# Will this change to a Trainium2 kernel pass its check?

The kernel runs 4 model parts in a row (aimv2, gmlpb, mamba370, rnnt) on the 8 cores of one Trainium2 chip. It is written with Tile and Bass and kept as a source tree under src/, which a build step joins into one file. The check builds it, runs it in the instruction-level simulator with the race detector on, and compares the outputs with a reference. The source before the change passes.

## The change

~~~diff
--- a/src/aimv2/attention.py
+++ b/src/aimv2/attention.py
@@ -1,8 +1,7 @@
 from src.aimv2.attend import Attend
 from src.aimv2.config import TILES
-from src.aimv2.loads import own_rows, qkv_weight
+from src.aimv2.loads import own_rows, qkv_weight, x_tile
 from src.aimv2.norm import Norm
-from src.aimv2.plan import XT
 from src.aimv2.qkv import gains, project, scale_weight, values
 from src.aimv2.scores import Scores
 from src.common import consts, vectors
@@ -12,7 +11,7 @@
 from src.common.lanes import Ring
 from src.common.section import behind, finished, section
 from src.gmlpb.position import permute
-EARLY = ("wp0", "wp1", "wo0", "wo1", "gate0")
+WEIGHTS = (3, 5, 9)
 PIECES = (0, 0, 0, 3, 3, 3, 3, 3, 4, 4)
 def attention(k):
     nc = k.nc
@@ -20,15 +19,14 @@
         norm = Norm(k, k.bank[0:2])
         nc.scalar.preload_act_table_set(LN_EXP)
         ready = consts.first(k)
-        norm.load(0)
-        ga, w = k.io[XT], k.io[XT + 1:]
-        ga.dma(nc.sync.dma_start(out=k["garows"][:], in_=k.ins["aimv2_g_a"].rearrange("(k p) -> k p", p=128)))
-        norm.load(1)
-        norm.load(2)
-        norm.load(3)
-        qkv_weight(k, 0, w[0])
-        norm.load(4)
-        qkv_weight(k, 1, w[1])
+        ga, w, own_lane, vector_lane = k.io[TILES], k.io[TILES + 1:TILES + 4], k.io[TILES + 4], k.io[TILES + 5]
+        for i in range(TILES):
+            x_tile(k, i)
+            if i == 0:
+                ga.dma(nc.sync.dma_start(out=k["garows"][:], in_=k.ins["aimv2_g_a"].rearrange("(k p) -> k p", p=128)))
+            if i in WEIGHTS:
+                qkv_weight(k, WEIGHTS.index(i), w[WEIGHTS.index(i)])
+        k.stream.issue("up4")
         k.pool.hold(nc.tensor, ready)
         k.pool.hold(nc.scalar, ready)
         view = gains(k, ga, k.bank[2])
@@ -36,15 +34,12 @@
         feed, scaled = Feed(), {}
         scores = Scores(k, k.bank[6:8], norm.copied)
         def between(i):
-            if i + XT in range(XT + 1, TILES + 1):
-                k.stream.issue(EARLY[i - 1])
             if i == 0:
                 flip_out(k, k["ga"][:].unsqueeze(1), *view)
             if i == 1:
                 scaled[0] = (k.dve, scale_weight(k, 0, w[0], nc.vector, k.dve))
             if i == 3:
                 scaled[1] = (k.dve, scale_weight(k, 1, w[1], nc.vector, k.dve))
-                qkv_weight(k, 2, w[2])
                 scaled[2] = (k.pool, scale_weight(k, 2, w[2], nc.gpsimd, k.pool))
                 feed.add(project(k, 0, 0, norm, k.bank[2], scaled[0]), project(k, 1, 0, norm, k.bank[3], scaled[1]))
             if i == 6:
@@ -56,10 +51,9 @@
                 scores.step()
         norm.run(between)
         consts.rest(k)
-        own = own_rows(k, k.io[XT + 4])
+        own = own_rows(k, own_lane)
         k.pool.hold(nc.gpsimd, k.pool(nc.gpsimd.memset(k["h0"][:], 0.0)))
-        rows = vectors.load(k, k.io[XT + 5])
-        k.stream.issue("up4")
+        rows = vectors.load(k, vector_lane)
         feed.add(project(k, 0, 2, norm, k.bank[2], scaled[0]), project(k, 1, 2, norm, k.bank[3], scaled[1]))
         for n in (0, 0, 1, 0, 0, 1) + (0,) * 8:
             feed.take()
@@ -77,7 +71,7 @@
         k.pe.hold(nc.gpsimd)
         permute(k)
         k.stream.issue("wzv")
-        attend.weights(0, 0)
+        attend.weights(0, 0, lambda j: scores.step(1, 1))
         for b in range(3):
             attend.weights(b, 1, lambda j: scores.step(j % 2, b + 1))
             if b:
@@ -87,12 +81,12 @@
             attend.products(b, 1, lambda r: scores.step(2, b + 1))
             attend.products(b, 2, lambda r: scores.step(1, b + 1))
             if b < 2:
-                attend.weights(b + 1, 0)
+                attend.weights(b + 1, 0, lambda j: scores.step(1, b + 2))
             attend.normalize(b)
         end = attend.place(2)
         finished(k, "send1a", (k.dve, placed))
         finished(k, "send1b", (k.dve, end))
-        finished(k, list(vectors.PLAN), (k.io[XT + 5], rows))
-        finished(k, ["xo_0", "xo_1", "gm_0", "gm_1"], (k.io[XT + 4], own))
+        finished(k, list(vectors.PLAN), (vector_lane, rows))
+        finished(k, ["xo_0", "xo_1", "gm_0", "gm_1"], (own_lane, own))
         behind(k)
 
--- a/src/aimv2/loads.py
+++ b/src/aimv2/loads.py
@@ -1,5 +1,4 @@
 import concourse.bass as bass
-from src.aimv2.plan import XT
 from src.common.dims import A, AB, ABC, B, C, D
 ALL = slice(None)
 def _cols(name, lo, n, k0=0, k1=1024):
@@ -14,7 +13,7 @@
 FIRST += [("gu5", [128, 2, 8, 256], _two(2560, 256))]
 DOWN = [[(f"down{n}{j}", [128, 8, 512], _down(n, j, cnt)) for j, cnt in enumerate((8, 8, 6))] for n in range(2)]
 def x_tile(k, i):
-    k.io[i % XT].dma(k.nc.sync.dma_start(out=k[f"xt{i % XT}"][:], in_=k.ins["aimv2_x"][128 * i:128 * i + 128, :]))
+    k.io[i].dma(k.nc.sync.dma_start(out=k[f"xt{i}"][:], in_=k.ins["aimv2_x"][128 * i:128 * i + 128, :]))
 def qkv_weight(k, i, lane):
     lane.dma(k.nc.sync.dma_start(out=k["wqkv"][:, :, i, :], in_=k.ins[f"aimv2_w_{'qkv'[i]}"].rearrange("(k p) n -> p k n", p=128)))
 def own_rows(k, lane):
--- a/src/aimv2/norm.py
+++ b/src/aimv2/norm.py
@@ -1,6 +1,5 @@
 from src.aimv2.config import TILES
-from src.aimv2.loads import x_tile
-from src.aimv2.plan import XN, XT
+from src.aimv2.plan import XN
 from src.common.dims import ACT, ALU
 from src.common.flips import flip, flip_out
 from src.common.norms import rstd
@@ -8,16 +7,11 @@
 ROOTS = ((0, 1), (1, 3), (3, 5), (5, 7), (7, 9), (9, 10))
 class Norm:
     def __init__(self, k, banks):
-        self.k, self.ready, self.freed, self.turned, self.banks = k, {}, {}, {}, banks
+        self.k, self.freed, self.turned, self.banks = k, {}, {}, banks
         self.drained, self.root, self.copied, self.squared = {}, {}, {}, 0
-    def load(self, i):
-        if i >= XT:
-            self.k.dve.hold(self.k.nc.sync, self.freed[i - XT])
-        x_tile(self.k, i)
-        self.ready[i] = self.k.io[i % XT].n
     def square(self, i):
-        k, nc, xt, st = self.k, self.k.nc, self.k[f"xt{i % XT}"], self.k["stats1"]
-        k.io[i % XT].hold(nc.scalar, self.ready[i])
+        k, nc, xt, st = self.k, self.k.nc, self.k[f"xt{i}"], self.k["stats1"]
+        k.io[i].hold(nc.scalar)
         k.act.hold(nc.scalar, self.squared)
         self.squared = k.act(nc.scalar.activation(k["junk"][:], xt[:], ACT.Square, scale=1 / 32, accum_out=st[:, 0, i:i + 1]))
         for lo, hi in ROOTS:
@@ -27,10 +21,10 @@
     def scale(self, i):
         k, nc = self.k, self.k.nc
         k.act.hold(nc.vector, self.root[i])
-        k.io[i % XT].hold(nc.vector, self.ready[i])
+        k.io[i].hold(nc.vector)
         if i >= XN:
             k.pe.hold(nc.vector, self.turned[i - XN])
-        self.freed[i] = k.dve(nc.vector.tensor_scalar(k[f"xn{i % XN}"][:], k[f"xt{i % XT}"][:], k["stats1"][:, 1, i:i + 1], None, ALU.mult))
+        self.freed[i] = k.dve(nc.vector.tensor_scalar(k[f"xn{i % XN}"][:], k[f"xt{i}"][:], k["stats1"][:, 1, i:i + 1], None, ALU.mult))
     def turn(self, i):
         k = self.k
         k.dve.hold(k.nc.tensor, self.freed[i])
@@ -55,8 +49,6 @@
                 self.square(i + 3)
             if i + 1 < TILES:
                 self.scale(i + 1)
-            if i + XT - 1 in range(XT, TILES):
-                self.load(i + XT - 1)
             self.turn(i)
             self.drain(i)
             between(i)
--- a/src/aimv2/plan.py
+++ b/src/aimv2/plan.py
@@ -1,8 +1,8 @@
-from src.aimv2.config import DIM, T
+from src.aimv2.config import DIM, T, TILES
 from src.common.arena import CONST, EXTRA, RECV
 from src.common.arena import WORK as W
 from src.common.dims import ABC, BF16, D, F32, OWN
-XT, XN, PT = 5, 4, 8
+XN, PT = 4, 8
 PLAN = {
     "hT": (W, [128, 8, T], BF16),
     "wqkv": (W + 20480, [128, 8, 3, 128], BF16),
@@ -13,8 +13,8 @@
     "ga": (W + 34400 + 256, [128, 8], F32),
     "stats1": (W + 34688, [128, 2, 16], F32),
     "junk": (W + 34816, [128, DIM], BF16),
-    **{f"xn{i}": (W + 38912 + 2048 * i, [128, DIM], BF16) for i in range(XN)},
-    **{f"xt{i}": (W + 47104 + 2048 * i, [128, DIM], BF16) for i in range(XT)},
+    **{f"xn{i}": (W + 36864 + 2048 * i, [128, DIM], BF16) for i in range(XN)},
+    **{f"xt{i}": (W + 45056 + 2048 * i, [128, DIM], BF16) for i in range(TILES)},
     **{f"pT{i}": (W + 38912 + 1024 * i, [128, 512], BF16) for i in range(PT)},
     "diag": (W + 47104, [128, 4, 128], BF16),
     "nmb0": (W + 48128, [128, 512], BF16),
--- a/src/common/kit.py
+++ b/src/common/kit.py
@@ -20,7 +20,7 @@
         self.kept, self.used = {}, None
         self.core = tc.nc.sync.partition_id()
         self.pe, self.act, self.dve, self.pool = self.engine_lanes = [Lane(tc, n) for n in ("pe", "act", "dve", "pool")]
-        self.io = [Lane(tc, f"io{i}") for i in range(11)]
+        self.io = [Lane(tc, f"io{i}") for i in range(16)]
         self.lanes = [*self.engine_lanes, *self.io]
         self.loose = set(self.io)
     def place(self, name, offset, shape, dtype=BF16):
--- a/src/gmlpb/dense_out.py
+++ b/src/gmlpb/dense_out.py
@@ -11,6 +11,9 @@
             tiles = slice(8 * h, 8 * h + 8)
             c = dve(nc.vector.tensor_tensor(prod[:, tiles], side[:, tiles], k["uT"][:, tiles], ALU.mult))
             dve.hold(nc.tensor, c)
+            if h == 0:
+                dve.hold(nc.sync, c)
+                k.stream.issue("rin0")
             k.stream.ready(nc.tensor, f"wout{h}")
             for u in range(8 * h, 8 * h + 8):
                 last = nc.tensor.matmul(k.bank[5][0:ABC, :], prod[:, u, :], k[f"wout{h}"][:, u % 8, :], start=u == 0, stop=False)
--- a/src/gmlpb/spatial.py
+++ b/src/gmlpb/spatial.py
@@ -7,13 +7,17 @@
     with section(k, "gmlpb_spatial"):
         recv, wposT, send, one = k["recv2"], k["wposT"], k["send3"], k["ones"]
         row = slice(64, 65)
-        copied = []
+        copied, started = [], False
         for q in range(2):
             for th in range(2):
                 ps = k.bank[2 * q + th]
                 for c in range(8):
                     nc.tensor.matmul(ps[0:ABC, 0:384], recv[:, c, TILE * q:TILE * q + TILE], wposT[:, c, 384 * th:384 * th + 384], start=c == 0, stop=False)
                 n = pe(nc.tensor.matmul(ps[0:ABC, 0:384], one[row, 0:ABC], k["brow"][row, 384 * th:384 * th + 384], start=False, stop=True))
+                if not started:
+                    started = True
+                    pe.hold(nc.sync, n)
+                    k.stream.issue("down12")
                 engine, lane = (nc.vector, k.dve) if th else (nc.scalar, k.act)
                 pe.hold(engine, n)
                 copy = engine.tensor_copy if th else engine.copy
--- a/src/mamba370/sequence.py
+++ b/src/mamba370/sequence.py
@@ -4,7 +4,7 @@
 from src.mamba370 import link
 from src.mamba370.mix import Mix
 from src.mamba370.project import Project, in_order
-from src.mamba370.steps import running_sum, step_sizes
+from src.mamba370.steps import running_sum, softplus, step_sizes
 EXP = "exp_and_others"
 def sequence(k):
     nc = k.nc
@@ -18,14 +18,15 @@
         k.stream.issue("mwo10")
         nc.scalar.preload_act_table_set(EXP)
         p.tile(2, nc.vector, k.dve)
+        ready = softplus(k, ready)
+        p.tile(3, nc.scalar, k.act)
+        p.tile(0, nc.vector, k.dve)
         mix = Mix(k, k.bank[5:7], running_sum(k, ready, k.bank[7], k.bank[0]))
-        p.tile(3, nc.vector, k.dve)
-        p.tile(0, nc.scalar, k.act)
-        mix.spread(0)
         p.conv(2)
         p.tile(1, nc.scalar, k.act)
+        mix.spread(0)
+        p.conv(3)
         mix.fade(0)
-        p.conv(3)
         mix.spread(1)
         p.conv(0)
         got, copied = link.links(k, [(k.dve, p.u[3]), (k.act, mix.rows), *p.evac.values()], [k.bank[1], k.bank[2], k.bank[0]])
--- a/src/mamba370/steps.py
+++ b/src/mamba370/steps.py
@@ -1,9 +1,10 @@
 from src.common.dims import ACT, ALU
 from src.mamba370.config import DT, T
+def wide(t):
+    return t.unsqueeze(1).to_broadcast([128, 4, 4])
 def step_sizes(k, bank):
     nc, pe, act, dve = k.nc, k.pe, k.act, k.dve
-    xb, ab, da, dt = k["xb"], k["ab"], k["da"], k["dtc"]
-    wide = lambda t: t.unsqueeze(1).to_broadcast([128, 4, 4])
+    xb, ab = k["xb"], k["ab"]
     for r in range(4):
         for kt in range(4):
             last = nc.tensor.matmul(bank[:, 4 * r:4 * r + 4], k["mhT"][:, kt, 128 * r:128 * r + 128], k["wf"][:, kt, DT:DT + 4], start=kt == 0, stop=kt == 3)
@@ -13,7 +14,11 @@
     for func, extra in ((ACT.Abs, {}), (ACT.Exp, {"scale": -1.0}), (ACT.Ln, {"bias": 1.0})):
         act.hold(nc.scalar)
         c = act(nc.scalar.activation(ab[:], (xb if func is ACT.Abs else ab)[:], func, **extra))
-    act.hold(nc.vector, c)
+    return c
+def softplus(k, ready):
+    nc, dve = k.nc, k.dve
+    xb, ab, da, dt = k["xb"], k["ab"], k["da"], k["dtc"]
+    k.act.hold(nc.vector, ready)
     dve(nc.vector.scalar_tensor_tensor(dt[:], xb[:], 0.0, ab[:], ALU.max, ALU.add))
     dve.hold(nc.vector)
     return dve(nc.vector.scalar_tensor_tensor(da[:], dt[:], -1.0, wide(k["hf"][:]), ALU.mult, ALU.mult))
~~~

## Review

The diff moves xn0 to xn3 down to W + 36864 and stretches xt from five tiles to TILES tiles from W + 45056 in src/aimv2/plan.py. This look reads that whole file: which names are placed over those offsets, and what do their sizes come to?

~~~text
$ cat -n src/aimv2/plan.py | sed -n '1,70p'
1	from src.aimv2.config import DIM, T
2	from src.common.arena import CONST, EXTRA, RECV
3	from src.common.arena import WORK as W
4	from src.common.dims import ABC, BF16, D, F32, OWN
5	XT, XN, PT = 5, 4, 8
6	PLAN = {
7	    "hT": (W, [128, 8, T], BF16),
8	    "wqkv": (W + 20480, [128, 8, 3, 128], BF16),
9	    "qT": (W + 26624, [128, T], BF16),
10	    "kT": (W + 29184, [128, T], BF16),
11	    "v": (W + 31744, [128, 10, 132], BF16),
12	    "garows": (W + 34400, [8, 128], BF16),
13	    "ga": (W + 34400 + 256, [128, 8], F32),
14	    "stats1": (W + 34688, [128, 2, 16], F32),
15	    "junk": (W + 34816, [128, DIM], BF16),
16	    **{f"xn{i}": (W + 38912 + 2048 * i, [128, DIM], BF16) for i in range(XN)},
17	    **{f"xt{i}": (W + 47104 + 2048 * i, [128, DIM], BF16) for i in range(XT)},
18	    **{f"pT{i}": (W + 38912 + 1024 * i, [128, 512], BF16) for i in range(PT)},
19	    "diag": (W + 47104, [128, 4, 128], BF16),
20	    "nmb0": (W + 48128, [128, 512], BF16),
21	    "nmb1": (W + 49152, [128, 512], BF16),
22	    "mixn": (W + 50176, [128, 4, 128], BF16),
23	    "send1a": (W + 57344, [128, 8, ABC], BF16),
24	    "send1b": (EXTRA + 6144, [128, 8, D], BF16),
25	    "mx": (CONST + 5216, [128, 10, 4], F32),
26	    "nm": (CONST + 5376, [128, 10], F32),
27	    "rinv": (CONST + 5440, [128, 12], F32),
28	    "recv1a": (RECV, [128, 8, ABC], BF16),
29	    "recv1b": (RECV + 1536, [128, 8, D], BF16),
30	    "x1_0": (W, [ABC, DIM], F32),
31	    "x1_1": (W + 4096, [128, 512], F32),
32	    "h2_0": (W + 6144, [ABC, DIM], BF16),
33	    "h2_1": (W + 8192, [128, 512], BF16),
34	    "h2T": (W + 9216, [128, 8, OWN], BF16),
35	    "y0_0": (W + 12352, [ABC, DIM], BF16),
36	    "y0_1": (W + 14400, [128, 512], BF16),
37	    "stats2": (W + 15424, [128, 16], F32),
38	    "hid": (W + 32768, [128, 22, OWN], BF16),
39	    "sg0": (W + 39808, [128, 3, OWN], BF16),
40	    "sg1": (W + 40768, [128, 3, OWN], BF16),
41	    "xo_0": (W + 59136, [ABC, DIM], BF16),
42	    "xo_1": (W + 61184, [128, 512], BF16),
43	    "gm_0": (W + 62208, [ABC, DIM], BF16),
44	    "gm_1": (W + 64256, [128, 512], BF16),
45	}
~~~

Taken with DIM at 1024 in two-byte elements, the diff's xt0 to xt9 span W+45056 to W+65536, so xt6 to xt9 lie under send1a and under xo_0, xo_1, gm_0 and gm_1 (W+59136 on). Since own_rows in src/aimv2/loads.py writes some tiles, this look asks what it fills, and with which wait.

~~~text
$ cat -n src/aimv2/loads.py | sed -n '1,50p'
1	import concourse.bass as bass
2	from src.aimv2.plan import XT
3	from src.common.dims import A, AB, ABC, B, C, D
4	ALL = slice(None)
5	def _cols(name, lo, n, k0=0, k1=1024):
6	    return lambda k: [(ALL, k.ins[name][k0:k1, lo:lo + n].rearrange("(k p) n -> p k n", p=128))]
7	def _two(lo, n):
8	    return lambda k: [((ALL, i), k.ins[f"aimv2_w_{m}"][:, lo:lo + n].rearrange("(k p) n -> p k n", p=128)) for i, m in enumerate(("gate", "up"))]
9	def _down(n, j, cnt):
10	    return lambda k: [((ALL, slice(0, cnt)), k.ins["aimv2_w_down"][1024 * j:1024 * j + 128 * cnt, 512 * n:512 * n + 512].rearrange("(k p) n -> p k n", p=128))]
11	FIRST = [(f"wo{j}", [128, 4, 1024], _cols("aimv2_w_o", 0, 1024, 512 * j, 512 * j + 512)) for j in range(2)]
12	for _j in range(5):
13	    FIRST += [(f"{m}{_j}", [128, 8, 512], _cols(f"aimv2_w_{m}", 512 * _j, 512)) for m in ("gate", "up")]
14	FIRST += [("gu5", [128, 2, 8, 256], _two(2560, 256))]
15	DOWN = [[(f"down{n}{j}", [128, 8, 512], _down(n, j, cnt)) for j, cnt in enumerate((8, 8, 6))] for n in range(2)]
16	def x_tile(k, i):
17	    k.io[i % XT].dma(k.nc.sync.dma_start(out=k[f"xt{i % XT}"][:], in_=k.ins["aimv2_x"][128 * i:128 * i + 128, :]))
18	def qkv_weight(k, i, lane):
19	    lane.dma(k.nc.sync.dma_start(out=k["wqkv"][:, :, i, :], in_=k.ins[f"aimv2_w_{'qkv'[i]}"].rearrange("(k p) n -> p k n", p=128)))
20	def own_rows(k, lane):
21	    nc, x, g = k.nc, k.ins["aimv2_x"], k.ins["aimv2_g_m"]
22	    pid = nc.gpsimd.partition_id()
23	    abc, d = k["xo_0"], k["xo_1"]
24	    lane.dma(nc.gpsimd.dma_start(out=abc[0:A, :], in_=x[0:480, :].rearrange("(i r) f -> i r f", i=10)[:, bass.ds(pid * 6, 6), :]))
25	    for out, lo, hi, n in ((abc[A:AB, :], 480, 512, B), (abc[AB:ABC, :], 512, 768, C)):
26	        lane.dma(nc.gpsimd.dma_start(out=out, in_=x[lo:hi, :][bass.ds(pid * n, n), :]))
27	    for n in range(2):
28	        lane.dma(nc.gpsimd.dma_start(out=d[D * n:D * n + D, :], in_=x[768:1280, 512 * n:512 * n + 512][bass.ds(pid * D, D), :]))
29	        lane.dma(nc.gpsimd.dma_start(out=k["gm_1"][D * n:D * n + D, :], in_=g[512 * n:512 * n + 512].partition_broadcast(D)))
30	    lane.dma(nc.gpsimd.dma_start(out=k["gm_0"][:], in_=g.partition_broadcast(ABC)))
31	    return lane.n
~~~

own_rows fills xo_0, xo_1, gm_0 and gm_1 by nc.gpsimd.dma_start and its lines 20 to 31 carry no wait of their own. These bytes now belong to xt6 to xt9 in the diff. This look reads src/aimv2/norm.py: who reads xt last, and does gpsimd take any wait there that follows those reads?

~~~text
$ cat -n src/aimv2/norm.py | sed -n '1,75p'
1	from src.aimv2.config import TILES
2	from src.aimv2.loads import x_tile
3	from src.aimv2.plan import XN, XT
4	from src.common.dims import ACT, ALU
5	from src.common.flips import flip, flip_out
6	from src.common.norms import rstd
7	ON_ACT = (4, 7)
8	ROOTS = ((0, 1), (1, 3), (3, 5), (5, 7), (7, 9), (9, 10))
9	class Norm:
10	    def __init__(self, k, banks):
11	        self.k, self.ready, self.freed, self.turned, self.banks = k, {}, {}, {}, banks
12	        self.drained, self.root, self.copied, self.squared = {}, {}, {}, 0
13	    def load(self, i):
14	        if i >= XT:
15	            self.k.dve.hold(self.k.nc.sync, self.freed[i - XT])
16	        x_tile(self.k, i)
17	        self.ready[i] = self.k.io[i % XT].n
18	    def square(self, i):
19	        k, nc, xt, st = self.k, self.k.nc, self.k[f"xt{i % XT}"], self.k["stats1"]
20	        k.io[i % XT].hold(nc.scalar, self.ready[i])
21	        k.act.hold(nc.scalar, self.squared)
22	        self.squared = k.act(nc.scalar.activation(k["junk"][:], xt[:], ACT.Square, scale=1 / 32, accum_out=st[:, 0, i:i + 1]))
23	        for lo, hi in ROOTS:
24	            if i == hi - 1:
25	                c = rstd(k, st[:, 1, lo:hi], st[:, 0, lo:hi], [(k.act, self.squared)])
26	                self.root.update({t: c for t in range(lo, hi)})
27	    def scale(self, i):
28	        k, nc = self.k, self.k.nc
29	        k.act.hold(nc.vector, self.root[i])
30	        k.io[i % XT].hold(nc.vector, self.ready[i])
31	        if i >= XN:
32	            k.pe.hold(nc.vector, self.turned[i - XN])
33	        self.freed[i] = k.dve(nc.vector.tensor_scalar(k[f"xn{i % XN}"][:], k[f"xt{i % XT}"][:], k["stats1"][:, 1, i:i + 1], None, ALU.mult))
34	    def turn(self, i):
35	        k = self.k
36	        k.dve.hold(k.nc.tensor, self.freed[i])
37	        self.wait(k.nc.tensor, i - 2)
38	        self.view, self.turned[i] = flip(k, self.banks[i % 2], k[f"xn{i % XN}"], 128, 8)
39	    def drain(self, i):
40	        k, out = self.k, self.k["hT"][:, :, 128 * i:128 * i + 128]
41	        if i in ON_ACT:
42	            k.pe.hold(k.nc.scalar, self.turned[i])
43	            self.drained[i] = (k.act, k.act(k.nc.scalar.copy(out, self.view)))
44	        else:
45	            self.drained[i] = (k.dve, flip_out(k, out, self.view, self.turned[i]))
46	    def wait(self, engine, tile):
47	        for lane in (self.k.dve, self.k.act):
48	            lane.hold(engine, max((c for t, (at, c) in self.drained.items() if at is lane and t <= tile), default=0))
49	    def run(self, between):
50	        for i in range(3):
51	            self.square(i)
52	        self.scale(0)
53	        for i in range(TILES):
54	            if i + 3 < TILES:
55	                self.square(i + 3)
56	            if i + 1 < TILES:
57	                self.scale(i + 1)
58	            if i + XT - 1 in range(XT, TILES):
59	                self.load(i + XT - 1)
60	            self.turn(i)
61	            self.drain(i)
62	            between(i)
~~~

norm.py shows the last read of each xt in scale on nc.vector (line 33), counted in freed, and no gpsimd wait there. This look reads lines 1 to 80 of src/aimv2/attention.py: between norm.run and own_rows, which hold puts nc.gpsimd behind those vector reads, and what orders the stream loads that the diff moves?

~~~text
$ cat -n src/aimv2/attention.py | sed -n '1,80p'
1	from src.aimv2.attend import Attend
2	from src.aimv2.config import TILES
3	from src.aimv2.loads import own_rows, qkv_weight
4	from src.aimv2.norm import Norm
5	from src.aimv2.plan import XT
6	from src.aimv2.qkv import gains, project, scale_weight, values
7	from src.aimv2.scores import Scores
8	from src.common import consts, vectors
9	from src.common.dims import LN_EXP
10	from src.common.feed import Feed, warm
11	from src.common.flips import flip_out
12	from src.common.lanes import Ring
13	from src.common.section import behind, finished, section
14	from src.gmlpb.position import permute
15	EARLY = ("wp0", "wp1", "wo0", "wo1", "gate0")
16	PIECES = (0, 0, 0, 3, 3, 3, 3, 3, 4, 4)
17	def attention(k):
18	    nc = k.nc
19	    with section(k, "aimv2_attention"):
20	        norm = Norm(k, k.bank[0:2])
21	        nc.scalar.preload_act_table_set(LN_EXP)
22	        ready = consts.first(k)
23	        norm.load(0)
24	        ga, w = k.io[XT], k.io[XT + 1:]
25	        ga.dma(nc.sync.dma_start(out=k["garows"][:], in_=k.ins["aimv2_g_a"].rearrange("(k p) -> k p", p=128)))
26	        norm.load(1)
27	        norm.load(2)
28	        norm.load(3)
29	        qkv_weight(k, 0, w[0])
30	        norm.load(4)
31	        qkv_weight(k, 1, w[1])
32	        k.pool.hold(nc.tensor, ready)
33	        k.pool.hold(nc.scalar, ready)
34	        view = gains(k, ga, k.bank[2])
35	        warm(k, k.bank[7], 8)
36	        feed, scaled = Feed(), {}
37	        scores = Scores(k, k.bank[6:8], norm.copied)
38	        def between(i):
39	            if i + XT in range(XT + 1, TILES + 1):
40	                k.stream.issue(EARLY[i - 1])
41	            if i == 0:
42	                flip_out(k, k["ga"][:].unsqueeze(1), *view)
43	            if i == 1:
44	                scaled[0] = (k.dve, scale_weight(k, 0, w[0], nc.vector, k.dve))
45	            if i == 3:
46	                scaled[1] = (k.dve, scale_weight(k, 1, w[1], nc.vector, k.dve))
47	                qkv_weight(k, 2, w[2])
48	                scaled[2] = (k.pool, scale_weight(k, 2, w[2], nc.gpsimd, k.pool))
49	                feed.add(project(k, 0, 0, norm, k.bank[2], scaled[0]), project(k, 1, 0, norm, k.bank[3], scaled[1]))
50	            if i == 6:
51	                feed.add(values(k, 0, norm, k.bank[4], scaled[2]))
52	            if i == 7:
53	                feed.add(project(k, 0, 1, norm, k.bank[2], scaled[0]), project(k, 1, 1, norm, k.bank[3], scaled[1]))
54	            feed.take(PIECES[i])
55	            if i > 6:
56	                scores.step()
57	        norm.run(between)
58	        consts.rest(k)
59	        own = own_rows(k, k.io[XT + 4])
60	        k.pool.hold(nc.gpsimd, k.pool(nc.gpsimd.memset(k["h0"][:], 0.0)))
61	        rows = vectors.load(k, k.io[XT + 5])
62	        k.stream.issue("up4")
63	        feed.add(project(k, 0, 2, norm, k.bank[2], scaled[0]), project(k, 1, 2, norm, k.bank[3], scaled[1]))
64	        for n in (0, 0, 1, 0, 0, 1) + (0,) * 8:
65	            feed.take()
66	            if (1, 1) in norm.copied:
67	                scores.step(n, 0)
68	        feed.drain()
69	        attend = Attend(k, scores, [k.bank[b] for b in (2, 3, 6, 7)], k.bank[4:6])
70	        feed.add(values(k, 1, norm, k.bank[5], scaled[2]), values(k, 2, norm, k.bank[4], scaled[2]))
71	        while feed.take():
72	            scores.step(1, 0)
73	        scores.step(12, 0)
74	        k.act.hold(nc.tensor)
75	        k.dve.hold(nc.tensor)
76	        scores.ring = Ring(k.bank[0:2])
77	        k.pe.hold(nc.gpsimd)
78	        permute(k)
79	        k.stream.issue("wzv")
80	        attend.weights(0, 0)
~~~

attention.py lines 57 to 59 put only consts.rest between norm.run and own_rows, and no hold on nc.gpsimd is written there; the stream orders were not shown and stay open. Which lines in src/common hold nc.gpsimd, define rest, or define issue for the moved up4, rin0 and down12?

~~~text
$ grep -rnE 'gpsimd|def (rest|first|issue|ready|hold|place|section|finished|behind|dma|spare|free)\b' src/common
src/common/section.py:3:def section(k, name):
src/common/section.py:18:def finished(k, names, *at):
src/common/section.py:21:def behind(k):
src/common/section.py:26:        k.pool.hold(k.nc.gpsimd)
src/common/section.py:27:        k.pool(k.nc.gpsimd.memset(t[64:65, 0:1], 0.0))
src/common/kit.py:26:    def place(self, name, offset, shape, dtype=BF16):
src/common/arena.py:18:    def place(self, name, offset, shape, dtype=BF16):
src/common/stream.py:25:    def issue(self, upto):
src/common/stream.py:34:    def ready(self, engine, *names):
src/common/lanes.py:10:    def dma(self, inst):
src/common/lanes.py:12:    def hold(self, engine, count=None):
src/common/consts.py:17:    k.nc.gpsimd.memset(k[name][:], value)
src/common/consts.py:19:    t, g = k[name][:], k.nc.gpsimd
src/common/consts.py:27:    t, g = k[name][:], k.nc.gpsimd
src/common/consts.py:30:def first(k):
src/common/consts.py:34:def rest(k):
src/common/consts.py:41:    t, g = k["sel"], k.nc.gpsimd
src/common/vectors.py:22:    start, pid = nc.gpsimd.dma_start, nc.gpsimd.partition_id()
~~~

The list shows a gpsimd hold in section.py line 26; in consts.py, first and rest begin at lines 30 and 34; issue is at stream.py line 25. The overwrite of xt6 to xt9 may still be guarded by placement: does place in src/common/kit.py order a new tile after older ones on its bytes?

~~~text
$ cat -n src/common/kit.py | sed -n '1,60p'
1	from src.common.arena import Arena
2	from src.common.dims import BF16
3	from src.common.lanes import Lane
4	class Banks:
5	    def __init__(self, k):
6	        self.k = k
7	    def __getitem__(self, b):
8	        if isinstance(b, slice):
9	            return [self[i] for i in range(8)[b]]
10	        if self.k.used is not None:
11	            self.k.used[f"bank{b}"] = self.k.arena.bank[b]
12	        return self.k.arena.bank[b]
13	class Kit:
14	    def __init__(self, tc, ins, outs, plans):
15	        self.tc, self.nc = tc, tc.nc
16	        self.ins, self.outs = {n: t[:] for n, t in ins.items()}, [o[:] for o in outs]
17	        self.arena = Arena(tc.nc)
18	        self.bank = Banks(self)
19	        self.plan = {n: p for plan in plans for n, p in plan.items()}
20	        self.kept, self.used = {}, None
21	        self.core = tc.nc.sync.partition_id()
22	        self.pe, self.act, self.dve, self.pool = self.engine_lanes = [Lane(tc, n) for n in ("pe", "act", "dve", "pool")]
23	        self.io = [Lane(tc, f"io{i}") for i in range(11)]
24	        self.lanes = [*self.engine_lanes, *self.io]
25	        self.loose = set(self.io)
26	    def place(self, name, offset, shape, dtype=BF16):
27	        t = self.kept[name] = self.arena.place(name, offset, shape, dtype)
28	        if self.used is not None:
29	            self.used[name] = t
30	        return t
31	    def __getitem__(self, name):
32	        if name not in self.kept:
33	            return self.place(name, *self.plan[name])
34	        if self.used is not None:
35	            self.used[name] = self.kept[name]
36	        return self.kept[name]
~~~

kit.py hands place on to arena.place, records the tile in used, and itself adds no wait (lines 26 to 36); whether arena.place does is not shown. This look reads src/common/arena.py: does arena.place order tiles that share bytes, and where do WORK, EXTRA and RECV lie?

~~~text
$ cat -n src/common/arena.py | sed -n '1,60p'
1	from concourse import mybir
2	from src.common.dims import BF16, F32
3	KB = 1024
4	TOTAL = 206 * KB
5	CONST = 0
6	RECV = 6 * KB
7	WORK = 22 * KB
8	RING = 86 * KB
9	SLOT = 8 * KB
10	SLOTS = 14
11	EXTRA = RING + SLOT * SLOTS
12	class Arena:
13	    def __init__(self, nc):
14	        self.nc = nc
15	        self.slab = nc.alloc_sbuf_tensor("arena", [128, TOTAL], mybir.dt.uint8)
16	        self.base = 16512
17	        self.bank = [nc.alloc_psum_tensor(f"bank{b}", [128, 512], F32) for b in range(8)]
18	    def place(self, name, offset, shape, dtype=BF16):
19	        return self.nc.alloc_sbuf_tensor_at(name, list(shape), dtype, offset=self.base + offset)
~~~

arena.place only calls alloc_sbuf_tensor_at (line 19) and writes no wait of its own. What remains ahead of own_rows on nc.gpsimd is scale_weight for the third weight and consts.rest. Which lines of src/aimv2/qkv.py define scale_weight, and does a hold there, given nc.gpsimd as its engine, reach scale of tiles 6 to 9?

~~~text
$ grep -rnE '.*' src/aimv2/qkv.py
1:from src.aimv2.config import CHUNKS, VTILES
2:from src.common.dims import ALU
3:from src.common.flips import flip
4:def gains(k, lane, bank):
5:    k.nc.gpsimd.memset(k["v"][:, :, 128:129], 1.0)
6:    lane.hold(k.nc.tensor)
7:    return flip(k, bank, k["garows"], 8, 1)
8:def scale_weight(k, i, lane, engine, mine):
9:    lane.hold(engine)
10:    k.dve.hold(engine)
11:    for kt in range(8):
12:        last = engine.tensor_scalar(k["wqkv"][:, kt, i], k["wqkv"][:, kt, i], k["ga"][:, kt:kt + 1], None, ALU.mult)
13:    return mine(last)
14:def project(k, i, chunk, norm, bank, scaled):
15:    nc, (c0, n, tile) = k.nc, CHUNKS[chunk]
16:    for kt in range(8):
17:        if kt == 0:
18:            scaled[0].hold(nc.tensor, scaled[1])
19:            norm.wait(nc.tensor, tile)
20:            k.act.hold(nc.tensor, norm.copied.get((i, chunk - 1), 0))
21:        last = nc.tensor.matmul(bank[:, 0:n], k["wqkv"][:, kt, i, :], k["hT"][:, kt, c0:c0 + n], start=kt == 0, stop=kt == 7)
22:        if kt == 7:
23:            k.pe.hold(nc.scalar, k.pe(last))
24:            norm.copied[i, chunk] = k.act(nc.scalar.copy(k["qk"[i] + "T"][:, c0:c0 + n], bank[:, 0:n]))
25:        if kt % 2:
26:            yield
27:def values(k, g, norm, bank, scaled):
28:    nc, (r0, cnt) = k.nc, VTILES[g]
29:    scaled[0].hold(nc.tensor, scaled[1])
30:    norm.wait(nc.tensor, r0 + cnt - 1)
31:    for r in range(cnt):
32:        for kt in range(8):
33:            cols = slice(128 * (r0 + r), 128 * (r0 + r) + 128)
34:            last = nc.tensor.matmul(bank[:, 128 * r:128 * r + 128], k["hT"][:, kt, cols], k["wqkv"][:, kt, 2, :], start=kt == 0, stop=kt == 7)
35:        if r == cnt - 1:
36:            k.pe.hold(nc.scalar, k.pe(last))
37:            norm.copied["v"] = k.act(nc.scalar.copy(k["v"][:, r0:r0 + cnt, 0:128], bank[:, 0:128 * cnt].rearrange("p (r e) -> p r e", e=128)))
38:        yield
~~~

qkv.py line 10 gives gpsimd a dve hold without a count, placed in between(3), when norm.run has issued scale up to tile 4; scale of tiles 5 to 9 is issued later. Does hold in src/common/lanes.py, without a count, mean the count at that moment, and does dma add any wait?

~~~text
$ cat -n src/common/lanes.py | sed -n '1,50p'
1	class Lane:
2	    def __init__(self, tc, name):
3	        self.sem, self.n, self.seen = tc.alloc_semaphore(name), 0, {}
4	    def restart(self):
5	        self.n, self.seen = 0, {}
6	    def __call__(self, inst, by=1):
7	        inst.then_inc(self.sem, by)
8	        self.n += by
9	        return self.n
10	    def dma(self, inst):
11	        return self(inst, 16)
12	    def hold(self, engine, count=None):
13	        count = self.n if count is None else count
14	        if count > self.seen.get(engine.engine, 0):
15	            engine.wait_ge(self.sem, count)
16	            self.seen[engine.engine] = count
17	class Ring:
18	    def __init__(self, items):
19	        self.items, self.turn = list(items), -1
20	        self.credit = [None] * len(self.items)
21	    def restart(self):
22	        self.credit = [None] * len(self.items)
23	    def take(self, *engines):
24	        self.turn += 1
25	        credit = self.credit[self.turn % len(self.items)]
26	        for lane, count in credit or ():
27	            for engine in engines:
28	                lane.hold(engine, count)
29	        return self.items[self.turn % len(self.items)]
30	    def give(self, *credit, back=0):
31	        self.credit[(self.turn - back) % len(self.items)] = credit
~~~

The second stretch ahead of own_rows on nc.gpsimd is consts.rest, listed at line 34 of src/common/consts.py. Does rest, or a helper it uses, take a wait that would put nc.gpsimd behind the vector reads of xt6 to xt9?

~~~text
$ cat -n src/common/consts.py | sed -n '1,60p'
1	from src.common.arena import CONST
2	from src.common.dims import ALU, BF16, F32, SEQ, STEPS
3	PLAN = {
4	    "ident": (CONST, [128, 128], BF16),
5	    "ones": (CONST + 256, [128, 128], BF16),
6	    "causal": (CONST + 512, [128, 128], BF16),
7	    "identf": (CONST + 768, [128, 128], F32),
8	    "sel": (CONST + 1280, [128, STEPS, 32], BF16),
9	    "eps": (CONST + 2944, [128, 1], F32),
10	    "fold": (CONST + 2976, [128, 128], F32),
11	    "fold4": (CONST + 4672, [128, 128], F32),
12	    "scrap": (CONST + 5184, [128, 1], F32),
13	    "causalf": (CONST + 5504, [128, 128], F32),
14	    "onef": (CONST + 6016, [128, 1], F32),
15	}
16	def _fill(k, name, value):
17	    k.nc.gpsimd.memset(k[name][:], value)
18	def _diagonals(k, name, fill, step=128):
19	    t, g = k[name][:], k.nc.gpsimd
20	    c = k.pool(g.memset(t, 0.0))
21	    k.pool.hold(g, c)
22	    for shift in range(step - 128, 128, step):
23	        c = k.pool(g.affine_select(out=t, in_=t, compare_op=ALU.not_equal, fill=fill, base=shift, pattern=[[-1, 128]], channel_multiplier=1))
24	        k.pool.hold(g, c)
25	    return c
26	def _causal(k, name):
27	    t, g = k[name][:], k.nc.gpsimd
28	    k.pool.hold(g, k.pool(g.memset(t, 1.0)))
29	    k.pool(g.affine_select(out=t, in_=t, compare_op=ALU.is_ge, fill=0.0, base=0, pattern=[[1, 128]], channel_multiplier=-1))
30	def first(k):
31	    _fill(k, "eps", 1e-5)
32	    _fill(k, "ones", 1.0)
33	    return _diagonals(k, "ident", 1.0)
34	def rest(k):
35	    _fill(k, "onef", 1.0)
36	    _diagonals(k, "identf", 1.0)
37	    _diagonals(k, "fold", 1.0, 64)
38	    _diagonals(k, "fold4", 0.25, 32)
39	    _causal(k, "causal")
40	    _causal(k, "causalf")
41	    t, g = k["sel"], k.nc.gpsimd
42	    k.pool.hold(g, k.pool(g.memset(t[:], 0.0)))
43	    k.pool(g.affine_select(out=t[:, :, 0:SEQ], in_=t[:, :, 0:SEQ], compare_op=ALU.not_equal, fill=1.0, base=0, pattern=[[-SEQ, STEPS], [-1, SEQ]], channel_multiplier=1))
~~~

The two files answer: lanes.py lines 12 to 16 take the count at the call, and consts.rest holds only the pool lane, so own_rows has no wait past scale(4). Open still: stream orders for up4, down12 and rin0. Does the race detector judge by semaphore order or by simulated time?

~~~text
$ grep -rnE '[Rr]ace|happens.before|vector clock' docs
(library or docs, not printed)
~~~

Those lines did not show whether the detector judges by semaphore order or simulated time; that stays unverified. The diff moves up4 forward and adds sync holds before rin0 and down12. In src/common/stream.py, where issue stands at line 25, what does issue wait for on the sync engine, and could that block?

~~~text
$ cat -n src/common/stream.py | sed -n '1,60p'
1	from src.common.arena import RING, SLOT, SLOTS
2	from src.common.lanes import Lane
3	from src.common.section import finished
4	class Stream:
5	    def __init__(self, k, loads, slots):
6	        self.k, self.loads, self.next = k, loads, 0
7	        self.lane = [Lane(k.tc, f"slot{s}") for s in range(SLOTS)]
8	        self.slot = {load[0]: s for load, s in zip(loads, slots, strict=True)}
9	        self.holder, self.freed = {}, set()
10	        self.credit, self.arrival = {}, {}
11	        k.lanes += self.lane
12	        k.loose |= set(self.lane)
13	    def restart(self):
14	        self.credit, self.arrival = {}, {}
15	    def take(self, engine):
16	        name, shape, _ = self.loads[self.next]
17	        s = self.slot[name]
18	        old = self.holder.get(s)
19	        assert old is None or old in self.freed, f"{name} would overwrite {old}, which is still in use"
20	        for lane, count in self.credit.pop(s, ()):
21	            lane.hold(engine, count)
22	        self.holder[s] = name
23	        self.next += 1
24	        return self.k.place(name, RING + SLOT * s, shape)
25	    def issue(self, upto):
26	        k = self.k
27	        while upto not in self.holder.values() or self.holder[self.slot[upto]] != upto:
28	            name, _, parts = self.loads[self.next]
29	            t, lane = self.take(k.nc.sync), self.lane[self.slot[name]]
30	            for where, src in parts(k):
31	                lane.dma(k.nc.sync.dma_start(out=t[where], in_=src))
32	            self.arrival[name] = lane.n
33	            finished(k, name, (lane, lane.n))
34	    def ready(self, engine, *names):
35	        for name in names:
36	            if name in self.arrival:
37	                self.lane[self.slot[name]].hold(engine, self.arrival[name])
38	    def release(self, name, lane, count, last=True):
39	        s = self.slot[name]
40	        arrived = [(self.lane[s], self.arrival[name])] if name in self.arrival else []
41	        finished(self.k, name, *arrived, (lane, count))
42	        if last:
43	            self.credit[s] = ((lane, count),)
44	            self.freed.add(name)
~~~

stream.py lines 15 to 33 show that issue waits on sync only for the credits of the slots it takes, with an assertion against live tiles; ring tiles start at RING, where xt9 ends. Open: the slot order around rin0 and down12, and the mamba reordering, whose files were not read. Does the unordered overwrite of xt6 to xt9 by own_rows decide the check?

## Verdict

1. The change gives each x tile its own buffer and lane: xt0 to xt9 from W+45056, 2048 bytes each, so xt6 starts at W+57344 and xt9 ends at W+65536.
2. plan.py lines 41 to 44 place xo_0, xo_1, gm_0 and gm_1 from W+59136 on. Before, xt4 ended at W+57344 (47104 + 5 * 2048), so own_rows touched no x tile. Now its tiles, from W+59136 to W+65280, share bytes with each of xt6 to xt9, in xt6 only the last 256.
3. own_rows (loads.py 20 to 31) issues these DMAs on nc.gpsimd without a wait. Ahead of it, scale_weight (qkv.py 9 and 10) holds the weight lane and dve; lanes.py line 13 takes the count at the call, in between(3), when scale has been issued up to tile 4. consts.rest holds only pool.
4. The vector reads of xt6 to xt9 in scale (norm.py 33) come later, and no dve hold on gpsimd follows. The DMAs and these reads are unordered; gpsimd has no hold on io6 to io9 either. This weighs most and should fire as a data race.
5. The tiles stop at RING (22 + 64 = 86 KB), so stream slots are clear of them. k.io has 16 lanes, enough for index TILES + 5 = 15.
6. Open: slot credits for rin0 and down12, and the mamba order, were not closed. They weigh less than step 4. Whether the detector uses semaphore order was not read; likely it does.

Forecast: data race.

## The check

~~~text
tile_stack_aimv2_gmlpb_mamba370_rnnt.py: 51 modules, 1899 lines
E   concourse.bass_interp.WorkerRaceCondition: Worker process crashed during simulation: 1 (exit code 1), 2 (exit code 1), 3 (exit code 1), 4 (exit code 1), 5 (exit code 1), 6 (exit code 1), 7 (exit code 1), 8 (exit code 1)
E   Worker 1 raised bass_rust.RaceCondition: Single-core race (core 0)
E   WRITE(timed_kernel/xo_0_573) without proper synchronization with prior op READ(timed_kernel/xt6_127) which is DVE instruction #28, but this WRITE is only synchronized with DVE instructions through #26. The current op is SDMA packets on SWDGE queue 0 (qPoolDynamic) engines 0,1,2,3,4,5,6,7,8,9 (#0 on engine 0).
E   Prior Instruction I-357 : DVE TensorScalarPtr wait:S[io6]>=16 out=[dt.bfloat16@timed_kernel/xn2_237_set:[[1024, 128], [1, 1024]]] in=[dt.bfloat16@timed_kernel/xt6_127_set:[[1024, 128], [1, 1024]], dt.float32@timed_kernel/stats1_188_set+22:[[32, 128], [1, 1]]] op0=AluOpType.mult reverse0=False op1=AluOpType.bypass reverse1=False apply_transpose=False is_tensor_scalar_addr=False is_scalar_tensor_tensor=False is_tensor_tensor_scan=False negate_second_output=False  update:S[dve]++1 layer=timed_kernel
E   Current Instruction I-575 :  PL DMACopy out=[dt.bfloat16@timed_kernel/xo_0_573_set:[[1024, 60], [1, 1], [1, 1024]], R64[Pool_bcreg0_lo:Pool_bcreg0_hi]] in=[dt.bfloat16@aimv2_x_set:R[Pool_tmp_4461][[49152, 10], [1024, 6], [1, 1024]], R64[Pool_bcreg0_lo:Pool_bcreg0_hi]] queue=qPoolDynamic mode=Copy oob_is_err=True cce_op=AluOpType.bypass single_packet=False ant_dge_precooked=False  update:S[io14]+=16 layer=timed_kernel
E   Prior READ AP: PhysicalAccessPattern(ap=[[1024, 128], [1, 1024]], offset=0, dtype=dt.bfloat16, dynamic_ap_info=None, memref='timed_kernel/xt6_127', memsetref='timed_kernel/xt6_127_set', shape_register=None, bass_ap=None)
E   Current WRITE AP: PhysicalAccessPattern(ap=[[1024, 60], [1, 1], [1, 1024]], offset=0, dtype=dt.bfloat16, dynamic_ap_info=None, memref='timed_kernel/xo_0_573', memsetref='timed_kernel/xo_0_573_set', shape_register=None, bass_ap=None)
E   Shadow view of prior READ:27
E   Shadow view of current WRITE:216
E   Prior Instruction Traceback:
E     File "test_sim_stack_aimv2_gmlpb_mamba370_rnnt.py", line 1161, in test_tile_stack_aimv2_gmlpb_mamba370_rnnt
E       _rtest()
E     File "test_sim_stack_aimv2_gmlpb_mamba370_rnnt.py", line 867, in test_tile_stack_aimv2_gmlpb_mamba370_rnnt
E       _ret = tile_stack_aimv2_gmlpb_mamba370_rnnt_kernel(tc, ins, outs)
E     File "src/main.py:26, in tile_stack_aimv2_gmlpb_mamba370_rnnt_kernel
E       schedule__run(k)
E     File "src/schedule.py:27, in schedule__run
E       aimv2_attention__attention(k)
E     File "src/aimv2/attention.py:52, in aimv2_attention__attention
E       norm.run(between)
E     File "src/aimv2/norm.py:51, in run
E       self.scale(i + 1)
E     File "src/aimv2/norm.py:27, in scale
E       self.freed[i] = k.dve(nc.vector.tensor_scalar(k[f"xn{i % aimv2_plan__XN}"][:], k[f"xt{i}"][:], k["stats1"][:, 1, i:i + 1], None, common_dims__ALU.mult))
E   Current Instruction Traceback:
E     File "test_sim_stack_aimv2_gmlpb_mamba370_rnnt.py", line 1161, in test_tile_stack_aimv2_gmlpb_mamba370_rnnt
E       _rtest()
E     File "test_sim_stack_aimv2_gmlpb_mamba370_rnnt.py", line 867, in test_tile_stack_aimv2_gmlpb_mamba370_rnnt
E       _ret = tile_stack_aimv2_gmlpb_mamba370_rnnt_kernel(tc, ins, outs)
E     File "src/main.py:26, in tile_stack_aimv2_gmlpb_mamba370_rnnt_kernel
E       schedule__run(k)
E     File "src/schedule.py:27, in schedule__run
E       aimv2_attention__attention(k)
E     File "src/aimv2/attention.py:54, in aimv2_attention__attention
E       own = aimv2_loads__own_rows(k, own_lane)
E     File "src/aimv2/loads.py:23, in aimv2_loads__own_rows
E       lane.dma(nc.gpsimd.dma_start(out=abc[0:common_dims__A, :], in_=x[0:480, :].rearrange("(i r) f -> i r f", i=10)[:, aimv2_loads__bass.ds(pid * 6, 6), :]))
E   caused by RuntimeError: in instruction I-575: OpDebugInfo(OpDebugInfoData { op_name: None, tensorizer_id: None, filename: Some("tile_stack_aimv2_gmlpb_mamba370_rnnt.py"), lineno: Some(529), bass_funcname: Some("aimv2_loads__own_rows"), kernel_name: Some("test_tile_stack_aimv2_gmlpb_mamba370_rnnt:timed_kernel"), 
E   (The other workers' errors are in this exception's `raised`, and on stderr.)
1 failed
~~~

## Finding the cause

The check names the race forecast: xo_0's write on gpsimd is synchronized with DVE through #26, while the xt6 read is DVE #28. A dve hold before own_rows looks sufficient for that pair. Which other placements in src use W plus an offset, so that a further tile over the new xt bytes would race next?

~~~text
$ grep -rnE '\((W|WORK|EXTRA|CONST|RECV)( \+ [0-9]+)?( \+ [0-9]+ \* \w+)?,' src
src/aimv2/plan.py:7:    "hT": (W, [128, 8, T], BF16),
src/aimv2/plan.py:8:    "wqkv": (W + 20480, [128, 8, 3, 128], BF16),
src/aimv2/plan.py:9:    "qT": (W + 26624, [128, T], BF16),
src/aimv2/plan.py:10:    "kT": (W + 29184, [128, T], BF16),
src/aimv2/plan.py:11:    "v": (W + 31744, [128, 10, 132], BF16),
src/aimv2/plan.py:12:    "garows": (W + 34400, [8, 128], BF16),
src/aimv2/plan.py:14:    "stats1": (W + 34688, [128, 2, 16], F32),
src/aimv2/plan.py:15:    "junk": (W + 34816, [128, DIM], BF16),
src/aimv2/plan.py:16:    **{f"xn{i}": (W + 36864 + 2048 * i, [128, DIM], BF16) for i in range(XN)},
src/aimv2/plan.py:17:    **{f"xt{i}": (W + 45056 + 2048 * i, [128, DIM], BF16) for i in range(TILES)},
src/aimv2/plan.py:18:    **{f"pT{i}": (W + 38912 + 1024 * i, [128, 512], BF16) for i in range(PT)},
src/aimv2/plan.py:19:    "diag": (W + 47104, [128, 4, 128], BF16),
src/aimv2/plan.py:20:    "nmb0": (W + 48128, [128, 512], BF16),
src/aimv2/plan.py:21:    "nmb1": (W + 49152, [128, 512], BF16),
src/aimv2/plan.py:22:    "mixn": (W + 50176, [128, 4, 128], BF16),
src/aimv2/plan.py:23:    "send1a": (W + 57344, [128, 8, ABC], BF16),
src/aimv2/plan.py:24:    "send1b": (EXTRA + 6144, [128, 8, D], BF16),
src/aimv2/plan.py:25:    "mx": (CONST + 5216, [128, 10, 4], F32),
src/aimv2/plan.py:26:    "nm": (CONST + 5376, [128, 10], F32),
src/aimv2/plan.py:27:    "rinv": (CONST + 5440, [128, 12], F32),
src/aimv2/plan.py:28:    "recv1a": (RECV, [128, 8, ABC], BF16),
src/aimv2/plan.py:29:    "recv1b": (RECV + 1536, [128, 8, D], BF16),
src/aimv2/plan.py:30:    "x1_0": (W, [ABC, DIM], F32),
src/aimv2/plan.py:31:    "x1_1": (W + 4096, [128, 512], F32),
src/aimv2/plan.py:32:    "h2_0": (W + 6144, [ABC, DIM], BF16),
src/aimv2/plan.py:33:    "h2_1": (W + 8192, [128, 512], BF16),
src/aimv2/plan.py:34:    "h2T": (W + 9216, [128, 8, OWN], BF16),
src/aimv2/plan.py:35:    "y0_0": (W + 12352, [ABC, DIM], BF16),
src/aimv2/plan.py:36:    "y0_1": (W + 14400, [128, 512], BF16),
src/aimv2/plan.py:37:    "stats2": (W + 15424, [128, 16], F32),
src/aimv2/plan.py:38:    "hid": (W + 32768, [128, 22, OWN], BF16),
src/aimv2/plan.py:39:    "sg0": (W + 39808, [128, 3, OWN], BF16),
src/aimv2/plan.py:40:    "sg1": (W + 40768, [128, 3, OWN], BF16),
src/aimv2/plan.py:41:    "xo_0": (W + 59136, [ABC, DIM], BF16),
src/aimv2/plan.py:42:    "xo_1": (W + 61184, [128, 512], BF16),
src/aimv2/plan.py:43:    "gm_0": (W + 62208, [ABC, DIM], BF16),
src/aimv2/plan.py:44:    "gm_1": (W + 64256, [128, 512], BF16),
src/common/consts.py:4:    "ident": (CONST, [128, 128], BF16),
src/common/consts.py:5:    "ones": (CONST + 256, [128, 128], BF16),
src/common/consts.py:6:    "causal": (CONST + 512, [128, 128], BF16),
(121 lines in all)
~~~

The list stopped at 40 of 121 lines, so tiles of the gmlpb and mamba370 parts remain unseen. Attention also fills h0 by a gpsimd memset and loads vectors. Which tiles in src outside aimv2 lie at WORK offsets from 50000 up, or at 45056 to 49999?

~~~text
$ grep -rnE '\((W|WORK) \+ (4[5-9]|5[0-9]|6[0-9])[0-9]{3}\b|"h0"|^    "?send1|vectors.PLAN' src
src/aimv2/plan.py:17:    **{f"xt{i}": (W + 45056 + 2048 * i, [128, DIM], BF16) for i in range(TILES)},
src/aimv2/plan.py:19:    "diag": (W + 47104, [128, 4, 128], BF16),
src/aimv2/plan.py:20:    "nmb0": (W + 48128, [128, 512], BF16),
src/aimv2/plan.py:21:    "nmb1": (W + 49152, [128, 512], BF16),
src/aimv2/plan.py:22:    "mixn": (W + 50176, [128, 4, 128], BF16),
src/aimv2/plan.py:23:    "send1a": (W + 57344, [128, 8, ABC], BF16),
src/aimv2/plan.py:24:    "send1b": (EXTRA + 6144, [128, 8, D], BF16),
src/aimv2/plan.py:41:    "xo_0": (W + 59136, [ABC, DIM], BF16),
src/aimv2/plan.py:42:    "xo_1": (W + 61184, [128, 512], BF16),
src/aimv2/plan.py:43:    "gm_0": (W + 62208, [ABC, DIM], BF16),
src/aimv2/plan.py:44:    "gm_1": (W + 64256, [128, 512], BF16),
src/aimv2/attention.py:55:        k.pool.hold(nc.gpsimd, k.pool(nc.gpsimd.memset(k["h0"][:], 0.0)))
src/aimv2/attention.py:89:        finished(k, list(vectors.PLAN), (vector_lane, rows))
src/common/vectors.py:15:    "h0": (CONST + 4384, [128, 128], BF16),
src/common/vectors.py:38:        lane.dma(start(out=k["h0"][32 * g:32 * g + 6, :], in_=ins["rnnt_h0"][:, 128 * g:128 * g + 128]))
src/gmlpb/plan.py:12:    "brow": (W + 47872, [128, HALF], BF16),
src/gmlpb/plan.py:13:    "gxn": (W + 50976, [ABC, DIM], BF16),
src/gmlpb/plan.py:14:    "ghT": (W + 52000, [128, 4, ABC], BF16),
src/gmlpb/plan.py:15:    "gstats": (W + 52768, [ABC, 32], F32),
src/gmlpb/plan.py:16:    "gv": (W + 52896, [ABC, HALF], F32),
src/gmlpb/plan.py:17:    "send3": (W + 52896, [ABC, CORES, 2, ABC], BF16),
src/gmlpb/plan.py:18:    "prod": (W + 55968, [ABC, 16, ABC], BF16),
src/gmlpb/plan.py:19:    "gvn": (W + 59040, [ABC, HALF], BF16),
src/gmlpb/plan.py:20:    "uT": (W + 62112, [ABC, 16, ABC], BF16),
src/mamba370/plan.py:10:    "mstats": (W + 64896, [128, 8], F32),
src/mamba370/plan.py:17:    "run": (W + 47872, [4, T], F32),
src/mamba370/plan.py:18:    "th0": (W + 49920, [128, T], BF16),
src/mamba370/plan.py:19:    "th1": (W + 50944, [128, T], BF16),
src/mamba370/plan.py:20:    "runc": (W + 51968, [128, 4, 4], F32),
src/mamba370/plan.py:21:    "dtc": (W + 52032, [128, 4, 4], F32),
src/mamba370/plan.py:22:    "vd": (W + 52096, [128, 4, 4, 64], BF16),
src/mamba370/plan.py:23:    "gtd": (W + 54144, [128, 4, 128], BF16),
src/mamba370/plan.py:24:    "gto": (W + 55168, [128, 768], BF16),
src/mamba370/plan.py:25:    "fdd0": (W + 56704, [128, 4, 128], BF16),
src/mamba370/plan.py:26:    "fdo0": (W + 57728, [128, 768], BF16),
src/mamba370/plan.py:29:    "dg": (W + 59264, [128, 4, 128], F32),
src/mamba370/plan.py:30:    **{f"ltd{i}": (W + 61312 + 1024 * i, [128, 4, 128], BF16) for i in range(2)},
src/rnnt/loop.py:25:    first = dve(nc.vector.tensor_copy(state[0][:], k["h0"][:]))
src/rnnt/loop.py:26:    flipped = turn(k, 0, k["h0"][:], first)
src/rnnt/plan.py:8:    "trT": (W + 45344, [128, STEPS + 1, 128], BF16),
(52 lines in all)
~~~

Those lines show h0 in CONST, clear of xt; tiles of other parts over xt belong to other plans. Within attention, pT, diag, nmb and mixn now cover xn1 to xn3 and xt0 to xt2, and send1a covers part of xt6. Which lines of src/aimv2 write those, and on which engine?

~~~text
$ grep -rnE 'pT\{|"diag"|nmb|"mixn"|"send1a"|"send1b"' src/aimv2
src/aimv2/config.py:9:CLASSES = [(0, 0, 480, "send1a", 0, 8, 0, A), (0, 480, 32, "send1a", 0, 8, A, B), (1, 0, 256, "send1a", 0, 8, AB, C),
src/aimv2/config.py:10:           (1, 256, 256, "send1b", 0, 4, 0, D), (2, 0, 256, "send1b", 4, 4, 0, D)]
src/aimv2/plan.py:18:    **{f"pT{i}": (W + 38912 + 1024 * i, [128, 512], BF16) for i in range(PT)},
src/aimv2/plan.py:19:    "diag": (W + 47104, [128, 4, 128], BF16),
src/aimv2/plan.py:20:    "nmb0": (W + 48128, [128, 512], BF16),
src/aimv2/plan.py:21:    "nmb1": (W + 49152, [128, 512], BF16),
src/aimv2/plan.py:22:    "mixn": (W + 50176, [128, 4, 128], BF16),
src/aimv2/plan.py:23:    "send1a": (W + 57344, [128, 8, ABC], BF16),
src/aimv2/plan.py:24:    "send1b": (EXTRA + 6144, [128, 8, D], BF16),
src/aimv2/attention.py:87:        finished(k, "send1a", (k.dve, placed))
src/aimv2/attention.py:88:        finished(k, "send1b", (k.dve, end))
src/aimv2/scores.py:28:            k.pe.hold(nc.vector, self.used["diag"])
src/aimv2/scores.py:30:            last = nc.vector.tensor_scalar(k["diag"][:, t, :], k["ident"][:], k["nm"][:, t0 + t:t0 + t + 1], None, ALU.mult)
src/aimv2/scores.py:33:        self.used["diag"] = k.pe(nc.tensor.matmul(bank[:, 0:n], k["ones"][:], k["diag"][:, 0:cnt, :], start=True, stop=True))
src/aimv2/scores.py:34:        k.pe.hold(nc.scalar, self.used["diag"])
src/aimv2/scores.py:37:        self.row_count[b] = k.act(nc.scalar.copy(k[f"nmb{b % 2}"][:, 0:n], bank[:, 0:n]))
src/aimv2/attend.py:18:            last = nc.tensor.matmul(self.banks[j][:, 0:n], k["ones"][row, :], k[f"nmb{b % 2}"][row, 0:n], start=False, stop=True)
src/aimv2/attend.py:23:            self.freed[j] = self.exp[b, r0 + j] = k.act(nc.scalar.activation(k[f"pT{s}"][:, 0:n], self.banks[j][:, 0:n], ACT.Exp, scale=SCALE))
src/aimv2/attend.py:35:                last = nc.tensor.matmul(out, k[f"pT{s}"][:, 128 * t:128 * t + 128], k["v"][:, r, 0:129], start=r == 0 and t % 2 == 0, stop=r == 9 and t % 2 == 1, skip_group_check=True)
src/aimv2/attend.py:47:            last = nc.scalar.activation(k["mixn"][:, t, :], out, ACT.Copy, scale=k["rinv"][:, 4 * b + t:4 * b + t + 1])
src/aimv2/attend.py:55:            last = nc.tensor.transpose(ps[:, 128 * t:128 * t + 128], k["mixn"][:, t, :], k["ident"][:])
~~~

scores.step is used inside between from tile 7 on (attention.py), so its writes may run while norm still works. Which engine and which hold does src/aimv2/scores.py give the first writes that could fall on old x tiles?

~~~text
$ cat -n src/aimv2/scores.py | sed -n '1,60p'
1	from src.aimv2.config import BLOCKS
2	from src.common.dims import ALU, AX
3	from src.common.lanes import Ring
4	class Scores:
5	    def __init__(self, k, banks, copied):
6	        self.k, self.ring, self.copied, self.row_count, self.used = k, Ring(banks), copied, {}, {}
7	        self.todo = [(b, t, j) for b, (c0, n) in enumerate(BLOCKS) for j in range(3) for t in range(c0 // 128, (c0 + n) // 128)]
8	    def step(self, count=1, block=None):
9	        k, nc = self.k, self.k.nc
10	        for _ in range(count):
11	            if not self.todo or block is not None and self.todo[0][0] > block:
12	                return
13	            b, t, j = self.todo.pop(0)
14	            c0, n = BLOCKS[j]
15	            k.act.hold(nc.tensor, max(self.copied[0, b], self.copied[1, j]))
16	            bank = self.ring.take(nc.tensor)
17	            k.pe.hold(nc.vector, k.pe(nc.tensor.matmul(bank[:, 0:n], k["qT"][:, 128 * t:128 * t + 128], k["kT"][:, c0:c0 + n], start=True, stop=True)))
18	            self.ring.give((k.dve, k.dve(nc.vector.tensor_reduce(k["mx"][:, t, j:j + 1], bank[:, 0:n], AX.X, ALU.max))))
19	            if not self.todo or self.todo[0][0] > b:
20	                self.close(b)
21	    def close(self, b):
22	        k, nc, (c0, n) = self.k, self.k.nc, BLOCKS[b]
23	        t0, cnt = c0 // 128, n // 128
24	        k.dve.hold(nc.vector)
25	        k.dve(nc.vector.tensor_reduce(k["nm"][:, t0:t0 + cnt], k["mx"][:, t0:t0 + cnt, 0:3], AX.X, ALU.max, negate=True))
26	        k.dve.hold(nc.vector)
27	        if b:
28	            k.pe.hold(nc.vector, self.used["diag"])
29	        for t in range(cnt):
30	            last = nc.vector.tensor_scalar(k["diag"][:, t, :], k["ident"][:], k["nm"][:, t0 + t:t0 + t + 1], None, ALU.mult)
31	        k.dve.hold(nc.tensor, k.dve(last))
32	        bank = self.ring.take(nc.tensor)
33	        self.used["diag"] = k.pe(nc.tensor.matmul(bank[:, 0:n], k["ones"][:], k["diag"][:, 0:cnt, :], start=True, stop=True))
34	        k.pe.hold(nc.scalar, self.used["diag"])
35	        if b > 1:
36	            k.pe.hold(nc.scalar, self.used[b - 2])
37	        self.row_count[b] = k.act(nc.scalar.copy(k[f"nmb{b % 2}"][:, 0:n], bank[:, 0:n]))
38	        self.ring.give((k.act, self.row_count[b]))
~~~

scores.py shows diag written on nc.vector and nmb on nc.scalar, each behind holds at lines 24 to 37, so they follow the xt reads. Its close takes used[b - 2] for block 2, and the diff now steps scores inside attend.weights for group 0 too. Where does src/aimv2/attend.py set that entry?

~~~text
$ cat -n src/aimv2/attend.py | sed -n '1,75p'
1	from src.aimv2.config import BLOCKS, CLASSES, GROUPS, SCALE
2	from src.aimv2.plan import PT
3	from src.common.dims import A, ACT, ALU, BF16, CORES, STEPS
4	class Attend:
5	    def __init__(self, k, scores, banks, acc):
6	        self.k, self.scores, self.banks, self.acc = k, scores, banks, acc
7	        self.freed, self.read, self.exp, self.slot, self.turn = {}, {}, {}, {}, 0
8	        self.acc_free = self.mix_free = 0
9	    def weights(self, b, g, between=lambda j: None):
10	        k, nc, (r0, cnt), (c0, n) = self.k, self.k.nc, GROUPS[g], BLOCKS[b]
11	        for j in range(cnt):
12	            k.act.hold(nc.tensor, self.freed.get(j, 0))
13	            nc.tensor.matmul(self.banks[j][:, 0:n], k["kT"][:, 128 * (r0 + j):128 * (r0 + j) + 128], k["qT"][:, c0:c0 + n], start=True, stop=False)
14	            between(j)
15	        k.act.hold(nc.tensor, self.scores.row_count[b])
16	        for j in range(cnt):
17	            row = slice(32 * j, 32 * j + 1)
18	            last = nc.tensor.matmul(self.banks[j][:, 0:n], k["ones"][row, :], k[f"nmb{b % 2}"][row, 0:n], start=False, stop=True)
19	        self.scores.used[b] = c = k.pe(last)
20	        for j in range(cnt):
21	            s = self.turn % PT
22	            k.pe.hold(nc.scalar, max(c, self.read.get(s, 0)))
23	            self.freed[j] = self.exp[b, r0 + j] = k.act(nc.scalar.activation(k[f"pT{s}"][:, 0:n], self.banks[j][:, 0:n], ACT.Exp, scale=SCALE))
24	            self.slot[b, r0 + j] = s
25	            self.turn += 1
26	    def products(self, b, g, between):
27	        k, nc, (r0, cnt), nt = self.k, self.k.nc, GROUPS[g], BLOCKS[b][1] // 128
28	        if g == 0:
29	            k.act.hold(nc.tensor, self.acc_free)
30	        for r in range(r0, r0 + cnt):
31	            k.act.hold(nc.tensor, self.exp[b, r])
32	            s = self.slot[b, r]
33	            for t in range(nt):
34	                out = self.acc[t // 2][:, 256 * (t % 2):256 * (t % 2) + 129]
35	                last = nc.tensor.matmul(out, k[f"pT{s}"][:, 128 * t:128 * t + 128], k["v"][:, r, 0:129], start=r == 0 and t % 2 == 0, stop=r == 9 and t % 2 == 1, skip_group_check=True)
36	            self.read[s] = self.last_product = k.pe(last)
37	            between(r)
38	    def normalize(self, b):
39	        k, nc, nt = self.k, self.k.nc, BLOCKS[b][1] // 128
40	        k.pe.hold(nc.vector, self.last_product)
41	        for h in range(nt // 2):
42	            k.dve(nc.vector.reciprocal(k["rinv"][:, 4 * b + 2 * h:4 * b + 2 * h + 2], self.acc[h][:].rearrange("p (t f) -> p t f", t=2)[:, :, 128]))
43	        k.dve.hold(nc.scalar)
44	        k.pe.hold(nc.scalar, self.mix_free)
45	        for t in range(nt):
46	            out = self.acc[t // 2][:, 256 * (t % 2):256 * (t % 2) + 128]
47	            last = nc.scalar.activation(k["mixn"][:, t, :], out, ACT.Copy, scale=k["rinv"][:, 4 * b + t:4 * b + t + 1])
48	        self.acc_free = k.act(last)
49	    def place(self, b):
50	        k, nc, nt = self.k, self.k.nc, BLOCKS[b][1] // 128
51	        k.act.hold(nc.tensor, self.acc_free)
52	        bank = self.scores.ring.take(nc.tensor)
53	        ps = bank[:].bitcast(BF16)
54	        for t in range(nt):
55	            last = nc.tensor.transpose(ps[:, 128 * t:128 * t + 128], k["mixn"][:, t, :], k["ident"][:])
56	        self.mix_free = k.pe(last)
57	        k.pe.hold(nc.vector, self.mix_free)
58	        for blk, lo, cols, name, core, cores, off, w in CLASSES:
59	            if blk == b:
60	                out, cells = k[name][:, core:core + cores, off:off + w], ps[:, lo:lo + cols]
61	                if w == A:
62	                    out, cells = out.rearrange("p c (i j) -> p c i j", i=STEPS), cells.rearrange("p (i c j) -> p c i j", i=STEPS, c=CORES)
63	                else:
64	                    cells = cells.rearrange("p (c l) -> p c l", l=w)
65	                last = nc.vector.tensor_copy(out, cells)
66	        c = k.dve(last)
67	        self.scores.ring.give((k.dve, c))
68	        return c
~~~

attend.py line 19 sets used[b] in each weights after its last score matmuls and ahead of the exponentials of lines 20 to 25; these stand behind the pe hold of line 22, and send1a is written on nc.vector (line 65) behind the pe hold of line 57, with nc.tensor itself held for act and dve in attention.py before the attend steps, so those overlaps look ordered. Open remain the stream orders for down12 and rin0. Which lines in src name those two, issue streams or release slots near them?

~~~text
$ grep -rnE 'stream\.(issue|release)|"rin0|rin\{|"down|Stream\(|slots' src
src/main.py:25:    k.stream = Stream(k, schedule.LOADS, schedule.SLOT)
src/aimv2/down.py:6:        k.stream.ready(nc.tensor, f"down{n}{f // 8}")
src/aimv2/down.py:7:        last = nc.tensor.matmul(bank[0:ABC, :], k["hid"][:, f, 0:ABC], k[f"down{n}{f // 8}"][:, f % 8, :], start=f == 0, stop=f == 21)
src/aimv2/down.py:11:                k.stream.release(f"down{n}{j}", pe, c, last=False)
src/aimv2/down.py:22:            k.stream.ready(nc.tensor, f"down{n}{f // 8}")
src/aimv2/down.py:23:            last = nc.tensor.matmul(bank[D * n:D * n + D, :], k["hid"][:, f, ABC:ABC + D], k[f"down{n}{f // 8}"][:, f % 8, :], start=f == 0, stop=f == 21)
src/aimv2/down.py:28:                    k.stream.release(f"down{n}{j}", pe, c)
src/aimv2/project.py:21:        k.stream.release(f"wo{j}", pe, c)
src/aimv2/dense.py:11:ISSUE = {1: "down01", 2: "win1", 3: "win0", 5: "wout1"}
src/aimv2/dense.py:18:        k.stream.issue("wpg")
src/aimv2/dense.py:28:                k.stream.issue(ISSUE[g])
src/aimv2/attention.py:29:        k.stream.issue("up4")
src/aimv2/attention.py:73:        k.stream.issue("wzv")
src/aimv2/loads.py:14:DOWN = [[(f"down{n}{j}", [128, 8, 512], _down(n, j, cnt)) for j, cnt in enumerate((8, 8, 6))] for n in range(2)]
src/aimv2/gate_up.py:29:                        k.stream.release(name, pe, c)
src/common/stream.py:5:    def __init__(self, k, loads, slots):
src/common/stream.py:8:        self.slot = {load[0]: s for load, s in zip(loads, slots, strict=True)}
src/gmlpb/dense_in.py:69:        k.stream.release(f"win{j}", pe, pe.n)
src/gmlpb/dense_out.py:16:                k.stream.issue("rin0")
src/gmlpb/dense_out.py:23:            k.stream.release(f"wout{h}", pe, c)
src/gmlpb/position.py:12:            k.stream.release(name, k.pool, c)
src/gmlpb/spatial.py:20:                    k.stream.issue("down12")
src/mamba370/sequence.py:18:        k.stream.issue("mwo10")
src/mamba370/sequence.py:48:        k.stream.release("wf", k.pe, k.pe.n)
src/mamba370/sequence.py:63:        k.stream.issue("mwo11")
src/mamba370/own.py:39:                k.stream.release(f"mwo{n}{h}", pe, c)
src/mamba370/weights.py:18:    k.stream.release(name, dve, dve(last), last=part > 0)
src/rnnt/drive.py:11:        k.stream.ready(nc.tensor, "rin0", "rin1")
src/rnnt/drive.py:13:            nc.tensor.matmul(ps[0:A, :], xT[:, kt, :], k[f"rin{kt // 2}"][:, kt % 2, gate, :], start=kt == 0, stop=False)
src/rnnt/drive.py:22:        k.stream.release(f"rin{h}", pe, c)
src/rnnt/last.py:27:        k.stream.issue("rup0")
src/rnnt/last.py:28:        k.stream.issue("rdn0")
src/rnnt/last.py:32:        k.stream.issue("rdn1")
src/rnnt/loop.py:61:        k.stream.release(f"rback{h}", pe, pe.n)
src/rnnt/mlp.py:90:        k.stream.release(name, pe, c)
src/rnnt/loads.py:13:GATES = [(f"rin{h}", [128, 2, 3, 512], _gates("rnnt_w_in", h, [(0, 0, 3)])) for h in range(2)]
~~~

The list shows where the named loads are issued and released; wout is released in dense_out.py line 23, and mamba loads in sequence.py line 48 (wf), own.py line 39 (mwo) and weights.py line 18. This look reads src/schedule.py: which load holds the slots of down12 and rin0 before them, and in which order do the sections run?

~~~text
$ cat -n src/schedule.py | sed -n '1,60p'
1	from src.aimv2 import loads as aimv2_loads
2	from src.aimv2.attention import attention
3	from src.aimv2.dense import dense
4	from src.common import exchange, outputs, vectors
5	from src.common.dims import AB, ABC
6	from src.common.section import section
7	from src.gmlpb import loads as gmlpb_loads
8	from src.gmlpb.dense_out import dense_out
9	from src.gmlpb.spatial import spatial
10	from src.mamba370 import loads as mamba_loads
11	from src.mamba370.sequence import sequence
12	from src.rnnt.last import last
13	from src.rnnt import loads as rnnt_loads
14	LOADS = [*gmlpb_loads.POSITION, *aimv2_loads.FIRST, *mamba_loads.W_IN, *aimv2_loads.DOWN[0], *gmlpb_loads.W_IN, *gmlpb_loads.W_OUT,
15	         *aimv2_loads.DOWN[1], *mamba_loads.W_OUT[0], *rnnt_loads.GATES, *mamba_loads.W_OUT[1], *rnnt_loads.DENSE]
16	SLOT = [*range(14), 0,
17	        1, 2, 3,
18	        4, 5, 6,
19	        7, 8, 9, 10, 11,
20	        12, 13, 0,
21	        1, 2,
22	        7, 8, 9, 10,
23	        11, 3,
24	        7, 8, 1, 2, 11]
25	def run(k):
26	    outs = k.outs
27	    attention(k)
28	    turn = "R e S t -> S e R t"
29	    exchange.send(k, (k["recv1a"][:], k["send1a"][:], turn), (k["recv1b"][:], k["send1b"][:], turn))
30	    with section(k, "vectors"):
31	        vectors.turn(k, k.bank[4:6])
32	    dense(k)
33	    exchange.send(k, (k["recv2"][:], k["gvn"][:].rearrange("p (s f) -> p s f", s=8), "R t S f -> S t R f"))
34	    spatial(k)
35	    exchange.send(k, (k["recv3"][:], k["send3"][:], "R f S q t -> S f R q t"))
36	    dense_out(k)
37	    exchange.send(k, (k["recv4"][:], k["send4"][:], "R p q l -> S p R q l"))
38	    y1, = outputs.gather(k, ("y1_all", k["y1"][:]))
39	    sequence(k)
40	    exchange.send(k, (k["recv5"][:], k["send5"][:], "R p S f l -> S p R f l"))
41	    first, = outputs.gather(k, ("y0_first", k["y0_0"][:]))
42	    last(k)
43	    outputs.store(k, outs[1], y1, ABC)
44	    y2, = outputs.gather(k, ("y2_all", k["y2"][:]))
45	    rest, = outputs.gather(k, ("y0_rest", k["y0_1"][:]))
46	    outputs.store(k, outs[0], first, ABC)
47	    outputs.store(k, outs[2], y2, AB)
48	    outputs.store_last(k, outs[0], rest)
49	    outputs.store_halves(k, outs[3], outputs.gather_halves(k, k["y3"]))
~~~

schedule.py puts down12 in slot 0 after gu5 and rin0 in slot 7; the build passed its assertion against live tiles. The mamba hunk moves tiles between engines. Does src/mamba370/project.py keep its bank and tile waits when tile 3 goes to scalar and tile 0 to vector?

~~~text
$ cat -n src/mamba370/project.py | sed -n '1,75p'
1	from src.common.dims import A, AB, ACT, ALU, CORES, STEPS
2	from src.common.lanes import Ring
3	from src.mamba370.config import VAL, Z
4	def in_order(k):
5	    nc, recv, hT = k.nc, k["recv4"], k["mhT"]
6	    k.pool(nc.gpsimd.memset(k["pre"][:, :, 0:4], 0.0))
7	    ready = []
8	    for t, (engine, lane) in enumerate(((nc.vector, k.dve), (nc.scalar, k.act), (nc.vector, k.dve), (nc.gpsimd, k.pool))):
9	        copy = engine.copy if engine is nc.scalar else engine.tensor_copy
10	        ready.append((lane, lane(copy(hT[:, t, 0:480].rearrange("p (i c j) -> p i c j", i=STEPS, c=CORES), recv[:, :, t, 0:A].rearrange("p c (i j) -> p i c j", i=STEPS)))))
11	    ready.append((k.dve, k.dve(nc.vector.tensor_copy(hT[:, :, 480:512].rearrange("p k (c j) -> p k c j", c=CORES), recv[:, :, :, A:AB].rearrange("p c k j -> p k c j")))))
12	    return ready
13	class Project:
14	    def __init__(self, k, banks, conv_banks):
15	        self.k, self.ring, self.conv_ring, self.evac, self.turned = k, Ring(banks), Ring(conv_banks), {}, 0
16	        self.u, self.last = {}, {}
17	    def dense(self, bank, lo, m):
18	        k = self.k
19	        for kt in range(4):
20	            last = k.nc.tensor.matmul(bank[0:m, :], k["wf"][:, kt, lo:lo + m], k["mhT"][:, kt, :], start=kt == 0, stop=kt == 3)
21	        return k.pe(last)
22	    def tile(self, f, engine, lane):
23	        k, bank = self.k, self.ring.take(self.k.nc.tensor)
24	        c = self.dense(bank, VAL + 128 * f, 128)
25	        k.pe.hold(engine, c)
26	        copy = engine.copy if engine is k.nc.scalar else engine.tensor_copy
27	        n = lane(copy(k["pre"][:, f, 4:516], bank[:]))
28	        self.ring.give((lane, n))
29	        self.evac[f] = (lane, n)
30	    def conv(self, f):
31	        k, nc, bank = self.k, self.k.nc, self.conv_ring.take(self.k.nc.tensor)
32	        lane, n = self.evac[f]
33	        lane.hold(nc.tensor, n)
34	        for j in range(4):
35	            last = nc.tensor.matmul(bank[:], k["dtap"][:, 4 * f + j, :], k["pre"][:, f, 1 + j:513 + j], start=j == 0, stop=j == 3)
36	        self.u[f] = self.silu(k["u"][:, f, :], bank, k.pe(last))
37	        self.conv_ring.give((k.dve, self.u[f]))
38	    def gate(self, f, bank):
39	        c = self.dense(bank, Z + 128 * f, 128)
40	        return self.silu(self.k["zs"][:, f, :], bank, c)
41	    def silu(self, out, bank, ready):
42	        k, th = self.k, self.k[f"th{self.turned % 2}"]
43	        k.pe.hold(k.nc.scalar, ready)
44	        k.dve.hold(k.nc.scalar, self.last.get(self.turned % 2, 0))
45	        c = k.act(k.nc.scalar.activation(th[:], bank[:], ACT.Tanh))
46	        k.act.hold(k.nc.vector, c)
47	        self.last[self.turned % 2] = n = k.dve(k.nc.vector.scalar_tensor_tensor(out, th[:], 1.0, bank[:], ALU.add, ALU.mult))
48	        self.turned += 1
49	        return n
~~~

running_sum now stands after softplus, tile 3 and tile 0 in src/mamba370/sequence.py and uses bank 7 and bank 0. Which banks and holds do the lines of src/mamba370/sequence.py give to these steps?

~~~text
$ cat -n src/mamba370/sequence.py | sed -n '1,65p'
1	from src.aimv2.down import down_first
2	from src.common.feed import Feed
3	from src.common.section import behind, finished, section
4	from src.mamba370 import link
5	from src.mamba370.mix import Mix
6	from src.mamba370.project import Project, in_order
7	from src.mamba370.steps import running_sum, softplus, step_sizes
8	EXP = "exp_and_others"
9	def sequence(k):
10	    nc = k.nc
11	    with section(k, "mamba_sequence"):
12	        p = Project(k, k.bank[1:3], k.bank[3:5])
13	        feed = Feed(down_first(k, 1, k.bank[0], 2))
14	        for lane, c in in_order(k):
15	            lane.hold(nc.tensor, c)
16	        ready = step_sizes(k, k.bank[7])
17	        k.pe.hold(nc.sync)
18	        k.stream.issue("mwo10")
19	        nc.scalar.preload_act_table_set(EXP)
20	        p.tile(2, nc.vector, k.dve)
21	        ready = softplus(k, ready)
22	        p.tile(3, nc.scalar, k.act)
23	        p.tile(0, nc.vector, k.dve)
24	        mix = Mix(k, k.bank[5:7], running_sum(k, ready, k.bank[7], k.bank[0]))
25	        p.conv(2)
26	        p.tile(1, nc.scalar, k.act)
27	        mix.spread(0)
28	        p.conv(3)
29	        mix.fade(0)
30	        mix.spread(1)
31	        p.conv(0)
32	        got, copied = link.links(k, [(k.dve, p.u[3]), (k.act, mix.rows), *p.evac.values()], [k.bank[1], k.bank[2], k.bank[0]])
33	        p.conv(1)
34	        mix.fade(1)
35	        mix.join(0)
36	        k.dve.hold(nc.tensor, mix.columns)
37	        vd = link.values(k, p.u[1], k.bank[7])
38	        k.dve.hold(nc.tensor, got)
39	        k.act.hold(nc.tensor, copied)
40	        p.gate(0, k.bank[1])
41	        mix.acc = k.bank[3:5]
42	        k.dve.hold(nc.tensor, p.u[1])
43	        mix.product(0, vd)
44	        mix.spread(2)
45	        mix.join(1)
46	        mix.fade(2)
47	        p.gate(1, k.bank[2])
48	        k.stream.release("wf", k.pe, k.pe.n)
49	        mix.product(1, vd)
50	        mix.spread(3)
51	        feed.take(2)
52	        mix.join(2)
53	        first = mix.finish(0, nc.gpsimd, k.pool)
54	        mix.fade(3)
55	        feed.take(2)
56	        mix.product(2, vd)
57	        mix.join(3)
58	        feed.take(3)
59	        mix.product(3, vd)
60	        end = mix.finish(1, nc.vector, k.dve)
61	        finished(k, "send5", (k.dve, end), (k.pool, first))
62	        behind(k)
63	        k.stream.issue("mwo11")
64	        feed.drain()
~~~

project.py and sequence.py show each moved tile step keeps its ring and engine holds (lines 22 to 37), so nothing there looks open; mix.py and link.py were not read. The race is at own_rows. Does a dve hold on nc.gpsimd before own_rows order its DMAs after the x reads and bring the check to a pass?

The message names the gpsimd DMA into xo_0 (loads.py line 24 before the change, 23 in the traceback) against DVE #28, the scale read of xt6 in norm.py; the DMA is synchronized only through DVE #26. The change in plan.py extended xt to ten tiles from W + 45056, so xt6 to xt9 (W + 57344 to W + 65536) now cover the bytes of xo_0, xo_1, gm_0 and gm_1 from W + 59136. The last dve hold on gpsimd before own_rows is in scale_weight, taken in between(3), when scale had been issued up to tile 4. consts.rest and own_rows take no dve hold. The old five tiles ended at W + 57344, below xo_0, so no wait was needed then.

~~~diff
--- a/src/aimv2/attention.py
+++ b/src/aimv2/attention.py
@@ -51,6 +51,7 @@
                 scores.step()
         norm.run(between)
         consts.rest(k)
+        k.dve.hold(nc.gpsimd, norm.freed[TILES - 1])
         own = own_rows(k, own_lane)
         k.pool.hold(nc.gpsimd, k.pool(nc.gpsimd.memset(k["h0"][:], 0.0)))
         rows = vectors.load(k, vector_lane)
~~~

The check likely passes. The hold puts own_rows behind scale of tile 9 and so behind the x loads and the square reads that scale waits for. A remaining failure would likely come from the mamba reordering or the moved stream loads, whose neighbours were not all read.

~~~text
tile_stack_aimv2_gmlpb_mamba370_rnnt.py: 51 modules, 1900 lines
Relative error of output 0 in the simulator: 3.386e-03
Relative error of output 1 in the simulator: 5.303e-03
Relative error of output 2 in the simulator: 7.127e-03
Relative error of output 3 in the simulator: 8.396e-03
1 passed
~~~

## Why

In src/aimv2/plan.py the change spreads ten xt tiles from W + 45056 to W + 65536, so xt6 to xt9 share bytes with xo_0, xo_1, gm_0 and gm_1. own_rows fills those four by DMAs on nc.gpsimd; the last dve hold on that engine before them, in scale_weight, is taken before scale of tiles 5 to 9 is issued. The RaceCondition names the write to xo_0 against the DVE read of xt6, instruction #28, with synchronization only through #26. A dve hold on nc.gpsimd for norm.freed[TILES - 1] before own_rows gave a pass; the runs do not show separately whether xt7 to xt9 would race. In these versions, the check passed without that added hold while the tiles of own_rows lay clear of xt, failed once they overlapped, and passed overlapping with it.

Read before the verdict: src/aimv2/plan.py:1-70, src/aimv2/loads.py:1-50, src/aimv2/norm.py:1-75, src/aimv2/attention.py:1-80, src/common/kit.py:1-60, src/common/arena.py:1-60, src/common/lanes.py:1-50, src/common/consts.py:1-60, src/common/stream.py:1-60.
